# Will this change to a Trainium2 kernel pass its check?

The kernel runs 3 model parts in a row (pythia, gemma, granited) on the 8 cores of one Trainium2 chip. It is written with Tile and Bass and kept as a source tree under src/, which a build step joins into one file. The check builds it, runs it in the instruction-level simulator with the race detector on, and compares the outputs with a reference. The source before the change passes.

## The change

~~~diff
--- a/src/common/exchange.py
+++ b/src/common/exchange.py
@@ -12,6 +12,7 @@
     buffers: dict
     arrivals: int
     counted: bool = False
+    wait: bool = False
     @property
     def slots(self):
         return self.arrivals + (IN_FLIGHT if self.counted else 0)
@@ -21,9 +22,9 @@
         self.sent = []
         self.seen = []
         self.windows = 0
-    def open(self, name, buffers, slots, counted=False):
+    def open(self, name, buffers, slots, counted=False, wait=False):
         self.windows += 1
-        return Window(self, name, buffers, slots, counted)
+        return Window(self, name, buffers, slots, counted, wait)
     def settle(self, left=0):
         while len(self.sent) > left:
             self.wait_sent(0)
@@ -36,13 +37,20 @@
         window.cc.wait_inc(slot, n, acquire_for_writing=[source], block_collective=True)
         window.free_sent.append(slot)
 class Window:
-    def __init__(self, exchange, name, buffers, slots, counted):
+    def __init__(self, exchange, name, buffers, slots, counted, wait):
         self.exchange, self.counted = exchange, counted
         every = [b[:] for b in buffers]
         sems = RING if exchange.windows == 1 else slots
-        with exchange.tc.collective(replica_groups=GROUP, sems=sems, shared_outs=every, stream=name) as cc:
-            cc.wait_entry_barrier(synchronizes=every)
-        self.cc, self.free, self.free_sent = cc, list(cc.sems)[-slots:], []
+        self.block = exchange.tc.collective(replica_groups=GROUP, sems=sems, shared_outs=every, stream=name)
+        self.cc = self.block.__enter__()
+        self.free, self.free_sent = list(self.cc.sems)[-slots:], []
+        if wait:
+            self.cc.wait_entry_barrier(synchronizes=every)
+            self.close()
+    def close(self):
+        if self.block:
+            self.block.__exit__(None, None, None)
+            self.block = None
     def slot(self):
         return self.free.pop(0)
     def sent_slot(self):
@@ -59,6 +67,7 @@
         inc = self.cc.remote_dma_broadcast_einops(
             out, in_, remote_sem=recv, local_sem=sent, sizes=sizes or None, **{form: pattern}
         )
+        self.close()
         self.exchange.seen.append(self.cc.wait_inc(recv, inc, acquire=[out]).ins)
         if self.counted:
             n = self.exchange.nc.gpsimd.remote_dma_broadcast_local_sem_inc
--- a/src/common/program.py
+++ b/src/common/program.py
@@ -48,5 +48,5 @@
         for buffer, (area, shape) in spec.buffers.items():
             self.t[buffer] = self.shelf(area).tile(buffer, shape, BF16, align=DMA_ALIGN)
         tiles = [*(self.t[buffer] for buffer in spec.buffers), *others]
-        setattr(self, name, self.exchange.open(f"{self.owner}_{name}", tiles, spec.slots, spec.counted))
+        setattr(self, name, self.exchange.open(f"{self.owner}_{name}", tiles, spec.slots, spec.counted, spec.wait))
 
--- a/src/gemma/loads.py
+++ b/src/gemma/loads.py
@@ -66,7 +66,7 @@
     yield gains(L)
     for g, tiles in enumerate(GATE_UP):
         for n in range(len(tiles)):
-            yield gate_up(L, g, n, per=(1, 2, 4)[g], pace=(6, 3, 6)[g])
+            yield gate_up(L, g, n, per=(1, 2, 5)[g], pace=3 if (g, n) == (1, 0) else 6)
     for late in range(2):
         for n in range(CORES // 2):
             yield w_down(L, late, n)
--- a/src/gemma/plan.py
+++ b/src/gemma/plan.py
@@ -19,7 +19,8 @@
     "w_gu0a": area(0, 9, "p_outb", "r0c"),
     "w_gu0b": area(9, 9, "p_outb", "r0c"),
     "w_gu0c": area(18, 9, "p_outb", "r0c"),
-    "w_gu1": area(28.5, 27, "p_tail", "r0e"),
+    "w_gu1a": area(28.5, 13.5, "p_tail", "r0e"),
+    "w_gu1b": area(42, 13.5, "p_tail", "r0e"),
     "w_gu2a": area(127.5, 7.5, "p_tail", "r1d"),
     "w_gu2b": area(142.5, 4.5, "p_tail", "r1d"),
     "w_gu2c": area(135, 7.5, "g_attn", "r1d"),
@@ -71,7 +72,7 @@
     "short_beside": banks(3, 1, "g_d0", "r2e"),
 }
 GATE_UP = (
-    ((0, 6, "w_gu0a"), (6, 12, "w_gu0b"), (12, 18, "w_gu0c")), ((0, 18, "w_gu1"),),
+    ((0, 6, "w_gu0a"), (6, 12, "w_gu0b"), (12, 18, "w_gu0c")), ((0, 9, "w_gu1a"), (9, 18, "w_gu1b")),
     ((0, 5, "w_gu2a"), (5, 8, "w_gu2b"), (8, 13, "w_gu2c"), (13, 18, "w_gu2d")),
 )
 SCRATCH = {
@@ -85,7 +86,7 @@
     "pair": Spec({
         "kv_all": ("kv_all", [P, NCH, 2, 2, TC]),
         "x_rows": ("x_rows", [P, NCH, DS]),
-    }, arrivals=2 * NCH, counted=True),
+    }, arrivals=2 * NCH, counted=True, wait=True),
     "rows": Spec({
         "recv_o0": ("recv_o0", [P, CORES, DS]),
         "h2T0": ("h2T0", [P, 1, CORES, DS]),
--- a/src/gemma/stage_attention.py
+++ b/src/gemma/stage_attention.py
@@ -20,11 +20,11 @@
     "load": lambda L: L.loads.some(1),
 }
 STEPS = """
-load rows tq0 qe0 tx10 xe10 tx11 xe11 tx12 xe12 k1 rk0 v1 tk0 ke0 kve1 kvx1 s0 th0 qa1 mm0 ex0 xr0 xr1 xr2 pn0 tp0 pe0 q1 a0 me0
+load load load load rows tq0 qe0 tx10 xe10 tx11 xe11 tx12 xe12 k1 rk0 v1 tk0 ke0 kve1 kvx1 s0 th0 qa1 mm0 ex0 xr0 xr1 xr2 pn0 tp0 pe0 q1 a0 me0
 rs2 rp2 rq1 o00 od00 o01 oc01 o02 od02 o03 oc03 px00 o04 od04 o05 oc05 o06 od06 o07 oc07 px01 add_one_to_gains
 tx20 xe20 tx21 xe21 tx22 xe22 enter_j tx30 xe30 k2 tx31 xe31 v2 kve2 kvx2 sq3 tx32 xe32 xr3 enter_k rk1 tq1 qe1 qa2 tk1 ke1
-q2 rq2 k3 ap0 ya0 yg0 rs3 rp3 v3 kve3 kvx3 ts0 ra0 rb0 s1 th1 x10 yc0 tq2 qe2 qa3 mm1 ex1 tz0 rc0 rd0 q3 rq3 enter_o h0
-th20 he0 hx0 late rk2 tk2 ke2 pn1 tp1 pe1 tq3 qe3 s2 th2 a1 me1 mm2 ex2 o10 od10 o11 oc11 o12 od12 o13 oc13 px10 pn2 tp2 pe2
+q2 rq2 k3 ap0 ya0 yg0 rs3 rp3 v3 kve3 kvx3 ts0 ra0 rb0 s1 th1 x10 yc0 tq2 qe2 qa3 mm1 ex1 rk2 q3 tz0 rc0 rd0 tk2 ke2 pn1 tp1 pe1 h0
+th20 he0 hx0 rq3 enter_o late tq3 qe3 s2 th2 a1 me1 mm2 ex2 o10 od10 o11 oc11 o12 od12 o13 oc13 px10 pn2 tp2 pe2
 o14 od14 o15 oc15 a2 me2 o16 od16 o17 oc17 px11 rk3 tk3 ke3 o20 od20 o21 oc21 o22 od22 o23 oc23 px20
 o24 od24 o25 oc25 o26 od26 o27 oc27 px21 s3 th3 mm3 ex3 pn3
 enter_mid w0 load_third g0 tp3 pe3 u0 gm0 a3 me3 w1 g1 ap1 ya1 yg1 u1 gm1 ts1 ra1 rb1 x11 yc1 o30 od30 o31 oc31 tz1 rc1 rd1
@@ -34,8 +34,10 @@
 """
 LAST = ("ts ra rb x1 yc", "tz rc rd h", "th2 he hx")
 def last_norms(L, n):
-    for name in LAST[n].split():
+    for name in LAST[n].split() if n < 3 else ():
         TABLE[name](L, NCH - 1)
+    if n == 3:
+        L.exchange.settle_key(("x1t", NCH - 1))
 def enter_j(L):
     for c in range(3):
         L.exchange.settle_key(("x_rows", c))
@@ -45,10 +47,10 @@
     L.arena.enter("g_k")
 def enter_o(L):
     L.arena.enter("g_o")
-    L.loads.until("gate_up23")
 def load_third(L):
-    section = L.loads.until("w_down00")
+    section = L.loads.until("gate_up23")
     L.stream.hold_section(section, L.h2_arrived, "leave the DMA engines to the exchanges of the first chunk")
+    L.loads.until("w_down00")
 def enter_mid(L):
     for c in range(NCH):
         L.exchange.settle_key(("kv", c))
--- a/src/granited/plan.py
+++ b/src/granited/plan.py
@@ -47,6 +47,6 @@
         yield name, (f"gathered{n}", shape)
 WINDOWS = {
     "gathers0": Spec(dict(gathered(0, "mix xm hid xa")), 11, counted=True),
-    "gathers1": Spec(dict(gathered(1, "last")), 4, counted=True),
+    "gathers1": Spec(dict(gathered(1, "last")), 4, counted=True, wait=True),
 }
 
--- a/src/granited/stage_decoder.py
+++ b/src/granited/stage_decoder.py
@@ -9,8 +9,8 @@
 from src.granited.residual import Residual, first_x
 LN_EXP, TANH = "natural_log_exp_and_others", "gelu_apprx_tanh_and_others"
 INPUT = (
-    "D00 Z0 D01 X00 g_d1 L2 D02 Z1 D03 X01 g_d2 L3 Z2 rope D04 D05 X02 g_d3 D06 D07 X03 P g_rows L4 keys0 keys1 keys2 keys3 "
-    "r0a L1 U00 S0 U01 G0 N0 F0 P r0s V00 V01 M0 U10 U11 G1 V10 V11 M1 U20 U21 G2 begin first Y0"
+    "D00 Z0 D01 X00 g_d1 L2 D02 Z1 D03 X01 g_d2 L3 Z2 rope D04 D05 X02 g_d3 Z3 D06 D07 X03 g_rows keys0 keys1 keys2 keys3 "
+    "r0a U00 S0 U01 G0 N0 F0 P r0s V00 V01 M0 U10 U11 G1 V10 V11 M1 U20 U21 G2 begin first loads_behind L5 Y0"
 )
 ORDERS = (
     "kv q score r0b open0 L3 soft V20 turn mix r0c L1 tanh V21 M2 U30 U31 G3 V30 input out "
--- a/src/pythia/stage_out.py
+++ b/src/pythia/stage_out.py
@@ -6,7 +6,7 @@
 from src.pythia.config import D, HW, MIX_TILES, NT
 from src.pythia.plan import REGIONS, SPLIT
 SCRIPT = (
-    "m0 s0 m1 s1 r0 g0 gain m2 s2 r1 g1 early m3 half s3 r2 g2 m4 load s4 r3 g3 m5 load s5 r4 g4 m6 s6 r5 g5 m7 s7 m8 s8 m9 s9 tail load load load r6 g6 "
+    "m0 s0 m1 s1 r0 g0 gain m2 s2 r1 g1 early m3 half s3 r2 g2 m4 load s4 r3 g3 m5 load s5 r4 g4 m6 s6 r5 g5 m7 s7 m8 s8 m9 s9 tail load r6 g6 "
     "tx00 tx01 xe00 xe01 sq0 tx02 xe02 rs0 rp0 k0 v0 kve0 kvx0 sq1 exp qa0 q0 sq2 r7 g7 rq0 rs1 rp1 r8 r9 g9"
 )
 def load_residual(L):
~~~

## Review

The change alters the entry barrier of collective windows, splits the tile w_gu1, moves loads in three stages and reorders scripts. First question: how does src/common/exchange.py open, close and count a window before the change, and who adds semaphores to its free lists?

~~~text
$ cat -n src/common/exchange.py | sed -n '1,80p'
1	from typing import NamedTuple
2	import concourse.bass as bass
3	from concourse.libnrt import PhysicalAddress, get_dma_mask_from_physical, logical_to_physical_core_id
4	from src.common.names import CORES, ENG, GROUP
5	from src.common.order import no_dep
6	GATHER = "R p f -> S p R f"
7	SCATTER = "R p S f -> S p R f"
8	RING = 64
9	IN_FLIGHT = 6
10	DMA_ENGINES = 16
11	class Spec(NamedTuple):
12	    buffers: dict
13	    arrivals: int
14	    counted: bool = False
15	    @property
16	    def slots(self):
17	        return self.arrivals + (IN_FLIGHT if self.counted else 0)
18	class Exchange:
19	    def __init__(self, tc):
20	        self.tc, self.nc = tc, tc.nc
21	        self.sent = []
22	        self.seen = []
23	        self.windows = 0
24	    def open(self, name, buffers, slots, counted=False):
25	        self.windows += 1
26	        return Window(self, name, buffers, slots, counted)
27	    def settle(self, left=0):
28	        while len(self.sent) > left:
29	            self.wait_sent(0)
30	    def settle_key(self, key):
31	        for i in reversed(range(len(self.sent))):
32	            if self.sent[i][4] == key:
33	                self.wait_sent(i)
34	    def wait_sent(self, i):
35	        window, slot, n, source, _ = self.sent.pop(i)
36	        window.cc.wait_inc(slot, n, acquire_for_writing=[source], block_collective=True)
37	        window.free_sent.append(slot)
38	class Window:
39	    def __init__(self, exchange, name, buffers, slots, counted):
40	        self.exchange, self.counted = exchange, counted
41	        every = [b[:] for b in buffers]
42	        sems = RING if exchange.windows == 1 else slots
43	        with exchange.tc.collective(replica_groups=GROUP, sems=sems, shared_outs=every, stream=name) as cc:
44	            cc.wait_entry_barrier(synchronizes=every)
45	        self.cc, self.free, self.free_sent = cc, list(cc.sems)[-slots:], []
46	    def slot(self):
47	        return self.free.pop(0)
48	    def sent_slot(self):
49	        if not self.counted:
50	            return None
51	        self.exchange.settle(IN_FLIGHT - 1)
52	        return self.free_sent.pop() if self.free_sent else self.slot()
53	    def gather(self, out, in_, pattern, key=None, **sizes):
54	        self._broadcast("repeat", out, in_, pattern, key, sizes)
55	    def scatter(self, out, in_, pattern, key=None, **sizes):
56	        self._broadcast("rearrange", out, in_, pattern, key, sizes)
57	    def _broadcast(self, form, out, in_, pattern, key, sizes):
58	        sent, recv = self.sent_slot(), self.slot()
59	        inc = self.cc.remote_dma_broadcast_einops(
60	            out, in_, remote_sem=recv, local_sem=sent, sizes=sizes or None, **{form: pattern}
61	        )
62	        self.exchange.seen.append(self.cc.wait_inc(recv, inc, acquire=[out]).ins)
63	        if self.counted:
64	            n = self.exchange.nc.gpsimd.remote_dma_broadcast_local_sem_inc
65	            self.exchange.sent.append((self, sent, n, in_, key))
66	        else:
67	            self.exchange.seen.append(self.cc.last_trigger.ins)
68	    def send(self, moves_of, engines, out, source, arrivals, key=None):
69	        sent, recv = self.sent_slot(), self.slot()
70	        ends = set()
71	        for arm in self.exchange.tc.SwitchCoreId([ENG.Pool], n=128):
72	            rank = arm.logical % CORES
73	            moves = moves_of(rank)
74	            self.cc.remote_dma_fused(transfers_to(arm, moves, recv.sem, engines), local_sem=sent)
75	            ends.add(len(moves) * engines)
76	            if arrivals(rank):
77	                self.cc.wait_inc(recv, arrivals(rank), acquire=[out])
78	        (end,) = ends
79	        self.exchange.sent.append((self, sent, end, source, key))
80	    def to_pair(self, halves, mine, key=None):
~~~

The lines showed that each window enters a collective, waits on an entry barrier over every buffer and exits it at once; free slots come from cc.sems and wait_sent. What is the full step table and order of src/gemma/stage_attention.py?

~~~text
$ cat -n src/gemma/stage_attention.py | sed -n '1,80p'
1	from src.common.names import BF16, P
2	from src.common.order import run_script
3	from src.gemma import attention, oproj, qkv
4	from src.gemma import stage_up as up
5	from src.gemma.config import MJ, NCH, TC
6	from src.gemma.stage_down import open_first
7	from src.gemma.tables import add_one_to_gains, alloc_rows, take_x_rows
8	TABLE = {
9	    "sq": qkv.step_sq, "rs": qkv.step_rs, "rp": qkv.step_rp, "tx": qkv.step_tx, "xe": qkv.step_xe, "k": qkv.step_k,
10	    "v": qkv.step_v, "kve": qkv.step_kve, "kvx": qkv.step_kvx, "rk": qkv.step_rk, "qa": qkv.step_qa,
11	    "q": qkv.step_q, "rq": qkv.step_rq, "tk": qkv.step_tk, "tq": qkv.step_tq, "ke": qkv.step_ke, "qe": qkv.step_qe,
12	    "s": attention.step_s, "th": attention.step_th, "mm": attention.step_mm, "ex": attention.step_ex,
13	    "pn": attention.step_pn, "tp": attention.step_tp, "pe": attention.step_pe, "a": attention.step_a,
14	    "me": attention.step_me, "o": oproj.step_o, "od": oproj.step_od, "oc": oproj.step_oc, "px": oproj.step_px,
15	    "ap": oproj.step_ap, "ya": oproj.step_ya, "yg": oproj.step_yg, "ts": oproj.step_ts, "ra": oproj.step_ra,
16	    "rb": oproj.step_rb, "x1": oproj.step_x1, "yc": oproj.step_yc, "tz": oproj.step_tz, "rc": oproj.step_rc,
17	    "rd": oproj.step_rd, "h": oproj.step_h, "th2": oproj.step_th2, "he": oproj.step_he, "hx": oproj.step_hx,
18	    "w": up.step_w, "u": up.step_u, "g": up.step_g, "gm": up.step_gm,
19	    "add_one_to_gains": add_one_to_gains, "xr": take_x_rows, "rows": lambda L: L.open_window("rows"), "late": lambda L: L.open_window("late"),
20	    "load": lambda L: L.loads.some(1),
21	}
22	STEPS = """
23	load rows tq0 qe0 tx10 xe10 tx11 xe11 tx12 xe12 k1 rk0 v1 tk0 ke0 kve1 kvx1 s0 th0 qa1 mm0 ex0 xr0 xr1 xr2 pn0 tp0 pe0 q1 a0 me0
24	rs2 rp2 rq1 o00 od00 o01 oc01 o02 od02 o03 oc03 px00 o04 od04 o05 oc05 o06 od06 o07 oc07 px01 add_one_to_gains
25	tx20 xe20 tx21 xe21 tx22 xe22 enter_j tx30 xe30 k2 tx31 xe31 v2 kve2 kvx2 sq3 tx32 xe32 xr3 enter_k rk1 tq1 qe1 qa2 tk1 ke1
26	q2 rq2 k3 ap0 ya0 yg0 rs3 rp3 v3 kve3 kvx3 ts0 ra0 rb0 s1 th1 x10 yc0 tq2 qe2 qa3 mm1 ex1 tz0 rc0 rd0 q3 rq3 enter_o h0
27	th20 he0 hx0 late rk2 tk2 ke2 pn1 tp1 pe1 tq3 qe3 s2 th2 a1 me1 mm2 ex2 o10 od10 o11 oc11 o12 od12 o13 oc13 px10 pn2 tp2 pe2
28	o14 od14 o15 oc15 a2 me2 o16 od16 o17 oc17 px11 rk3 tk3 ke3 o20 od20 o21 oc21 o22 od22 o23 oc23 px20
29	o24 od24 o25 oc25 o26 od26 o27 oc27 px21 s3 th3 mm3 ex3 pn3
30	enter_mid w0 load_third g0 tp3 pe3 u0 gm0 a3 me3 w1 g1 ap1 ya1 yg1 u1 gm1 ts1 ra1 rb1 x11 yc1 o30 od30 o31 oc31 tz1 rc1 rd1
31	h1 o32 od32 o33 oc33 px30 th21 he1 hx1 o34 od34 o35 oc35 o36 od36 o37 oc37 px31 w2 g2 u2 gm2 w3 g3 ap2 ya2 yg2 enter_late
32	u3 gm3 ts2 ra2 rb2 x12 w4 g4 yc2 tz2 rc2 rd2 h2 u4 gm4 th22 he2 hx2 w5 g5 u5 gm5 early w6 g6 u6 gm6 w7 g7 u7 gm7
33	w8 g8 u8 gm8 ap3 enter_last ya3 yg3 open_end
34	"""
35	LAST = ("ts ra rb x1 yc", "tz rc rd h", "th2 he hx")
36	def last_norms(L, n):
37	    for name in LAST[n].split():
38	        TABLE[name](L, NCH - 1)
39	def enter_j(L):
40	    for c in range(3):
41	        L.exchange.settle_key(("x_rows", c))
42	    L.arena.enter("g_j")
43	def enter_k(L):
44	    L.exchange.settle_key(("x_rows", 3))
45	    L.arena.enter("g_k")
46	def enter_o(L):
47	    L.arena.enter("g_o")
48	    L.loads.until("gate_up23")
49	def load_third(L):
50	    section = L.loads.until("w_down00")
51	    L.stream.hold_section(section, L.h2_arrived, "leave the DMA engines to the exchanges of the first chunk")
52	def enter_mid(L):
53	    for c in range(NCH):
54	        L.exchange.settle_key(("kv", c))
55	    L.arena.enter("g_mid")
56	    L.hid = {0: L.place("hid0", [P, MJ, 1, TC], BF16)}
57	def enter_late(L):
58	    L.arena.enter("g_late")
59	    for key in ("w_down01", "w_down02"):
60	        L.loads.until(key)
61	def enter_last(L):
62	    for c in (2, 3):
63	        L.exchange.settle_key(("part_o", c))
64	    L.arena.enter("g_last")
65	    L.loads.until("w_down03")
66	TABLE.update({
67	    "warm": lambda L, n: L.consts.warm_up(L.acc([P, 512]), n), "enter_j": enter_j, "enter_k": enter_k, "enter_o": enter_o, "enter_mid": enter_mid, "load_third": load_third, "enter_late": enter_late,
68	    "enter_last": enter_last,
69	})
70	def first_steps(L, y0):
71	    L.x = y0
72	    step = lambda do: lambda *numbers: do(L, *numbers)
73	    steps = {name: step(TABLE[name]) for name in "tx xe sq rs rp k v kve kvx qa q rq".split()}
74	    return {**steps, "exp": lambda: L.nc.scalar.preload_act_table_set("exp_and_others")}
75	def run(L, others):
76	    alloc_rows(L)
77	    L.qT = L.place("qT", [P, 2, NCH, TC], BF16)
78	    L.kT = L.place("kT", [P, 2, NCH, TC], BF16)
79	    run_script(STEPS, {**TABLE, **others, "open_end": open_first}, L, nc=L.nc)
~~~

In the change, w_gu1 and its load pace change together with the script. Which lifetimes, regions and windows does src/gemma/plan.py set around w_gu1, kv_all and x_rows?

~~~text
$ cat -n src/gemma/plan.py | sed -n '1,80p'
1	from src.common.arena import area, banks
2	from src.common.exchange import Spec
3	from src.common.names import CORES, P
4	from src.gemma.config import DS, NCH, TC
5	AREAS = {
6	    "w_k": area(97.5, 4.5, "p_out", "g_k"),
7	    "w_v": area(102, 4.5, "p_out", "g_k"),
8	    "w_q": area(106.5, 9, "p_out", "g_k"),
9	    "w_o": area(115.5, 9, "p_out", "g_mid"),
10	    "rotary": area(124.5, 2, "p_out", "g_mid"),
11	    "gain_row": area(152.5, 4.5, "p_out", "p_outb"),
12	    "gain_a": area(157, 4.5, "p_out", "g_k"),
13	    "kv_all": area(161.5, 4, "p_out", "g_mid"),
14	    "mask": area(165.5, 0.75, "p_out", "g_o"),
15	    "tables": area(166.25, 3.25, "p_out", "g_d2"),
16	    "x_rows": area(169.5, 2.25, "p_out", "g_d2"),
17	    "sums": area(171.75, 2.75, "p_out", "r2e"),
18	    "xT_first": area(188.5, 4.5, "p_out", "p_tail"),
19	    "w_gu0a": area(0, 9, "p_outb", "r0c"),
20	    "w_gu0b": area(9, 9, "p_outb", "r0c"),
21	    "w_gu0c": area(18, 9, "p_outb", "r0c"),
22	    "w_gu1": area(28.5, 27, "p_tail", "r0e"),
23	    "w_gu2a": area(127.5, 7.5, "p_tail", "r1d"),
24	    "w_gu2b": area(142.5, 4.5, "p_tail", "r1d"),
25	    "w_gu2c": area(135, 7.5, "g_attn", "r1d"),
26	    "w_gu2d": area(58, 7.5, "g_o", "r1d"),
27	    "kv_mine": area(55.5, 2, "p_tail", "g_o"),
28	    "q_work": area(152.5, 4, "p_tail", "g_o"),
29	    "junk": area(147.5, 5, "p_tail", "g_k"),
30	    "xT": area(57.5, 9, "g_attn", "g_k"),
31	    "h2T0": area(66.5, 4.5, "g_attn", "g_last"),
32	    "h2T": area(77.5, 13.5, "g_o", "r1d"),
33	    "qT": area(71, 2, "g_attn", "g_o"),
34	    "kT": area(73, 2, "g_attn", "g_o"),
35	    "a_work": area(174.5, 14, "g_attn", "g_d2"),
36	    "recv_o0": area(193, 4.5, "g_attn", "g_mid"),
37	    "recv_o1": area(95.5, 4.5, "g_o", "g_mid"),
38	    "recv_o2": area(100, 4.5, "g_o", "g_mid"),
39	    "recv_o3": area(91, 4.5, "g_o", "g_late"),
40	    "part_o0": area(188.5, 4.5, "g_attn", "g_late"),
41	    "part_o1": area(106.5, 4.5, "g_o", "g_late"),
42	    "small": area(198.5, 8.25, "g_attn", "r2e"),
43	    "act0": area(147.5, 1, "g_mid", "g_last"),
44	    "act1": area(148.5, 1.5, "g_rows", "r1d"),
45	    "hid0": area(55.5, 2.25, "g_mid", "g_d3"),
46	    "hid1": area(95.5, 6.75, "g_rows", "r2e"),
47	    "w_down00": area(150.5, 10.25, "g_mid", "g_d0"),
48	    "w_down01": area(116, 10.25, "g_late", "g_d1"),
49	    "w_down02": area(95.5, 10.25, "g_late", "g_d2"),
50	    "w_down03": area(105.75, 10.25, "g_last", "g_d3"),
51	    "w_down10": area(36.5, 10.25, "r1a", "r2e"),
52	    "w_down11": area(127.5, 10.25, "r1e", "r2e"),
53	    "w_down12": area(137.75, 10.25, "r1e", "r2e"),
54	    "w_down13": area(77.5, 10.25, "r1e", "r2e"),
55	    "recv0": area(188.5, 4.5, "g_last", "r0a"),
56	    "recv1": area(46.75, 4.5, "r1b", "r2e"),
57	    "recv2": area(51.25, 4.5, "r1b", "r2e"),
58	    "recv3": area(91, 4.5, "r1b", "r2e"),
59	    "part0": area(193, 4.5, "g_d0", "r0a"),
60	    "part1": area(58, 4.5, "r1e", "r2e"),
61	    "o_mine": area(174.5, 2.25, "g_rows", "r2e"),
62	    "work": area(176.75, 3.5, "g_rows", "r2e"),
63	    "rows1": area(161.5, 4.5, "r2a", "r2e"),
64	    "rows2": area(62.5, 4.5, "r2a", "r2e"),
65	    "rows3": area(16, 4.5, "r2a", "r2e"),
66	    "acc": banks(0, 4, "p_out", "g_last"),
67	    "turned": banks(4, 2, "p_out", "g_last"),
68	    "short": banks(6, 2, "p_out", "g_last"),
69	    "acc_beside": banks(0, 2, "g_d0", "r2e"),
70	    "turned_beside": banks(2, 1, "g_d0", "r2e"),
71	    "short_beside": banks(3, 1, "g_d0", "r2e"),
72	}
73	GATE_UP = (
74	    ((0, 6, "w_gu0a"), (6, 12, "w_gu0b"), (12, 18, "w_gu0c")), ((0, 18, "w_gu1"),),
75	    ((0, 5, "w_gu2a"), (5, 8, "w_gu2b"), (8, 13, "w_gu2c"), (13, 18, "w_gu2d")),
76	)
77	SCRATCH = {
78	    "junk": {"junk": 1}, "q_work": {"by_cos": 1, "by_sin": 1, "rotated": 4},
79	    "a_work": {
80	        "s": 2, "prob": 2, "probT": 2, "mix_mine": 2, "yg": 2, "junk_y": 1, "h2": 1, "h2_left": 1, "x1t": 3,
~~~

The lines of stage_attention showed that its open_end step is open_first, imported from src/gemma/stage_down.py. Which windows open there, and which steps send and settle?

~~~text
$ cat -n src/gemma/stage_down.py | sed -n '1,80p'
1	from src.common.handover import Output
2	from src.common.names import ALU, BF16, CORES, F32, P
3	from src.common.norms import square_sum
4	from src.common.pe import accumulate, copy_in_turn
5	from src.gemma.config import DS, MJ, NCH, TC
6	from src.gemma.oproj import power, row_mean, row_sum
7	from src.gemma.stage_up import late_words
8	PARTS = 4
9	def project_down(L, c, b):
10	    nc = L.nc
11	    if b % 2 == 0:
12	        L.pieces += 1
13	        L.exchange.settle_key(("part", L.pieces - PARTS))
14	        L.part[c, b // 2] = L.pieces, L.place(f"part{min(c, 1)}", [P, 2, DS], BF16, bufs=PARTS)
15	    ps = L.acc([P, DS])
16	    columns = slice(b % 2 * DS, (b % 2 + 1) * DS)
17	    late, n = min(c, 1), max(c - 1, 0)
18	    accumulate(nc, ps[:], [(L.hid[late][:, k, n, :], L.w_down[late, b // 2][:, k, columns]) for k in range(MJ)])
19	    copy_in_turn(nc, b)(L.part[c, b // 2][1][:, b % 2, :], ps[:])
20	def exchange_piece(L, c, n):
21	    number, part = L.part[c, n]
22	    L.layout.scatter(L.end1 if c else L.end0, L.t[f"recv{c}"][:, 2 * n : 2 * n + 2, :], part[:], ("part", number))
23	def sum_rows(L, c):
24	    nc = L.nc
25	    L.ps_y2[c] = L.short([P, DS])
26	    L.layout.add_parts(L.ps_y2[c], L.t[f"recv{c}"])
27	    if c == 0:
28	        L.o_mine = L.place("o_mine", [P, NCH, DS], BF16)
29	    L.st_mine[2, c] = L.shelf("work").tile("ss2", [P, 1], F32, bufs=2)
30	    squares = L.shelf("work").tile("squares", [P, DS], BF16, bufs=2)
31	    square_sum(nc, squares[:], L.ps_y2[c][:], L.st_mine[2, c][:])
32	    L.y2[c] = L.shelf("work").tile("y2", [P, DS], F32, bufs=2)
33	    nc.vector.tensor_tensor(L.y2[c][:], L.ps_y2[c][:], L.gains[:, 2, :], ALU.mult)
34	def row_norm(L, c):
35	    total = row_sum(L, L.st_mine[2, c])
36	    r3 = L.shelf("work").tile("r3", [P, 1], F32, bufs=2)
37	    row_mean(L, r3, total)
38	    power(L, r3)
39	    L.nc.vector.scalar_tensor_tensor(
40	        L.o_mine[:, c, :], L.y2[c][:], r3[:], L.x1[:, c, :], ALU.mult, ALU.add
41	    )
42	def rows_at(L, c):
43	    return L.t[f"rows{c}"] if c else L.y.tiles[0]
44	def finish(L, c):
45	    if c:
46	        L.layout.send_to_root(L.end_rows, rows_at(L, c)[:], L.o_mine[:, c, :])
47	    else:
48	        L.layout.gather(L.end0, rows_at(L, c), L.o_mine[:, c, :])
49	def store(L, c):
50	    tile = rows_at(L, c)
51	    Output(L, [tile]).store(slice(c * TC, (c + 1) * TC), tile[:].rearrange("t b f -> t (b f)"))
52	def open_first(L):
53	    L.y = Output.place(L, ["y1"], [P, CORES, DS])
54	    L.open_window("end0", *L.y.tiles)
55	def begin(L):
56	    L.beside, L.pieces = "_beside", 0
57	def settle_parts(L):
58	    L.exchange.settle()
59	class Beside:
60	    def __init__(self, L, last_norms):
61	        self.L, self.last_norms = L, last_norms
62	    @property
63	    def y(self):
64	        return self.L.y
65	    def words(self):
66	        step = lambda do: lambda *numbers: do(self.L, *numbers)
67	        return {
68	            "D": step(project_down), "X": step(exchange_piece), "S": step(sum_rows), "N": step(row_norm),
69	            "F": step(finish), "Y": step(store), "P": step(settle_parts), "O": step(lambda L: L.open_window("end1")),
70	            "W": step(lambda L, n: L.loads.some(n)), "Z": step(self.last_norms), **late_words(step),
71	        }
72	    def place(self):
73	        return [self.L.tile(f"rows{c}", [P, CORES, DS], BF16, f"rows{c}") for c in range(1, NCH)]
74	    def use(self, window):
75	        self.L.end_rows = window
~~~

The change edits the INPUT order of src/granited/stage_decoder.py. What do the tokens P, Z, L, loads_behind, begin, first and open0 run, and in which order?

~~~text
$ cat -n src/granited/stage_decoder.py | sed -n '1,80p'
1	from src.common.handover import Output
2	from src.common.names import BF16
3	from src.common.order import behind, run_script, see_all
4	from src.common.pe import copy_in_turn, transposes
5	from src.granited.attend import mix, scores, softmax, turn
6	from src.granited.config import B, LAYERS
7	from src.granited.mlp import down_proj, gate_up, gather_hid, out_proj
8	from src.granited.project import alloc_keys, prep_keys, project_kv, project_q
9	from src.granited.residual import Residual, first_x
10	LN_EXP, TANH = "natural_log_exp_and_others", "gelu_apprx_tanh_and_others"
11	INPUT = (
12	    "D00 Z0 D01 X00 g_d1 L2 D02 Z1 D03 X01 g_d2 L3 Z2 rope D04 D05 X02 g_d3 D06 D07 X03 P g_rows L4 keys0 keys1 keys2 keys3 "
13	    "r0a L1 U00 S0 U01 G0 N0 F0 P r0s V00 V01 M0 U10 U11 G1 V10 V11 M1 U20 U21 G2 begin first Y0"
14	)
15	ORDERS = (
16	    "kv q score r0b open0 L3 soft V20 turn mix r0c L1 tanh V21 M2 U30 U31 G3 V30 input out "
17	    "r0d L8 V31 M3 U40 U41 G4 V40 V41 M4 gate_up silu r0e L6 U50 U51 G5 V50 V51 M5 U60 U61 G6 down send ahead "
18	    "next0 next1 next2 next3 V60 V61 M6",
19	    "r1a L6 W1 kv q score r1b L2 O soft U70 turn mix r1c L2 tanh U71 G7 V70 V71 M7 out r1d L2 U80 U81 G8 V80 V81 M8 "
20	    "gate_up silu r1e W1 L4 D10 D11 X10 D20 D21 X20 D30 D31 X30 down send ahead next0 next1 next2 next3",
21	    "r2a open1 W1 L2 kv q score r2b W1 L3 soft D12 turn mix tanh D13 X11 D22 D23 X21 D32 D33 X31 r2c L2 out "
22	    "D14 D15 X12 D24 D25 X22 D34 D35 X32 r2d gate_up silu D16 D17 X13 D26 D27 X23 D36 D37 X33 S1 N1 F1 "
23	    "r2e down last S2 N2 F2 S3 N3 F3 stores_behind Y1 Y2 Y3",
24	)
25	def begin(L, y):
26	    L.nc.scalar.preload_act_table_set(LN_EXP)
27	    L.tables.take_x(y)
28	    L.residual = Residual(L)
29	def wait_behind(L, engine, inst):
30	    behind(L.tc, engine.nop().ins, inst.ins, "leave the DMA engines to the gather")
31	def open_window(L, n, before):
32	    L.open_window(f"gathers{n}", *(before.place() if n else ()))
33	    if n:
34	        before.use(L.gathers1)
35	def out(L, l):
36	    L.x = L.residual.send("xm", out_proj(L, l))[:]
37	def send(L, l):
38	    L.x = L.residual.send("xa", L.y)[:]
39	def ahead(L):
40	    alloc_keys(L)
41	    L.nc.scalar.preload_act_table_set(LN_EXP)
42	def run(L, before):
43	    for l, order in enumerate((INPUT + " " + ORDERS[0], *ORDERS[1:])):
44	        names = [f"r{l}{part}" for part in "abcde"] + "g_d1 g_d2 g_d3 g_rows r0s".split()
45	        stages = {name: (lambda stage: lambda: L.arena.enter(stage))(name) for name in names}
46	        run_script(order, {
47	            **stages, **before.words(), "L": lambda n: L.w.some(n),
48	            "loads_behind": lambda: wait_behind(L, L.nc.sync, L.arrived),
49	            "exchange_behind": lambda: wait_behind(L, L.nc.gpsimd, L.arrived),
50	            "stores_behind": lambda: wait_behind(L, L.nc.sync, L.nc.gpsimd.nop()),
51	            "begin": lambda: begin(L, before.y), "open": lambda n: open_window(L, n, before),
52	            "w": lambda *digits: L.consts.warm_up(L.bank("warming"), int("".join(map(str, digits)))),
53	            "keys": lambda n: (n or alloc_keys(L), prep_keys(L, l, n)), "next": lambda n: prep_keys(L, l + 1, n),
54	            "rope": lambda: L.tables.rope(L.psum()), "first": lambda: first_x(L),
55	            "kv": lambda: project_kv(L, l), "q": lambda: project_q(L, l), "score": lambda: scores(L, l),
56	            "soft": lambda: softmax(L, l), "turn": lambda: turn(L, l), "mix": lambda: mix(L, l),
57	            "tanh": lambda: L.nc.scalar.preload_act_table_set(TANH), "input": lambda: L.residual.load(L.tables.x_own),
58	            "out": lambda: out(L, l), "gate_up": lambda: gate_up(L, l), "silu": lambda: gather_hid(L, l),
59	            "ahead": lambda: ahead(L), "down": lambda: down_proj(L, l), "send": lambda: send(L, l),
60	            "last": lambda: last(L, L.residual.last(L.y)),
61	        }, nc=L.nc)
62	    see_all(L.tc, L.nc.sync, [*L.stream.seen, *L.exchange.seen])
63	    y = Output(L, [L.t["last"]])
64	    y.store(slice(None), y.tiles[0][:].rearrange("b r n -> b (r n)"), by_all=True, queue=L.nc.scalar)
65	    L.exchange.settle()
66	def last(L, res):
67	    nc = L.nc
68	    o = L.small("osb", [B, 128, 2], BF16)
69	    for t in range(2):
70	        ps = L.ring("products", [B, 128], BF16)
71	        transposes(nc, [(ps[:], res[:, 32 * t : 32 * t + 32])], L.ident[:])
72	        copy_in_turn(nc, t + 1)(o[:, :, t], ps[:])
73	    L.gather("last", o[:].rearrange("b q t -> b (q t)"), "o")
~~~

Hazards: h0 before enter_o; part0 and x1t sources without P; L.arrived; the held section gate_up23. With the change, no P settles part0 and x1t before g_rows; Z3 settles x1t of chunk 3, a send settles the oldest entries beyond five, and the next P comes behind F0. Which granited tiles lie on 174.5 to 197.5, and from which stage?

~~~text
$ cat -n src/granited/plan.py | sed -n '1,55p'
1	from src.common.arena import area, banks
2	from src.common.exchange import Spec
3	from src.common.names import CORES, P
4	from src.granited.config import B
5	AREAS = {
6	    "gathered0": area(166.25, 5, "r0b", "r2e"),
7	    "gathered1": area(102.5, 4, "r2a", "r2e"),
8	    "table32": area(76.25, 0.75, "g_mid", "r2e"),
9	    "consts": area(71, 5.25, "g_mid", "r2e"),
10	    "kt": area(180.25, 8.25, "g_d3", "r2a"),
11	    "small": area(188.5, 8.5, "r0s", "r2e"),
12	    "products": banks(4, 4, "g_d0", "r2e"),
13	    "keys": banks(4, 4, "g_d0", "r2e"),
14	    "warming": banks(0, 1, "r1a", "r2e"),
15	}
16	PAGES = {
17	    "g_d1": {0: "k0 150.5 k1 154.5"},
18	    "g_d2": {0: "kv 118.5 q0 122.5 q1 66.5"},
19	    "g_rows": {0: "v0 102.5 v1 106.5 o0 110.5 o1 114.5"},
20	    "r0a": {0: "gu0 150.5"},
21	    "r0b": {0: "gu1 118.5 d0 161.5 d1 66.5"},
22	    "r0c": {0: "gu2 102.5"},
23	    "r0d": {0: "gu3 0 d2 8 d3 12", 1: "k0 16 k1 20 kv 24 q0 110.5 q1 114.5"},
24	    "r0e": {1: "v0 150.5 v1 154.5 o0 118.5 o1 122.5 gu0 102.5 gu1 0"},
25	    "r1a": {1: "gu2 8 gu3 16 d0 161.5 d1 66.5 d2 28.5 d3 32.5"},
26	    "r1b": {2: "k0 110.5 k1 114.5"},
27	    "r1c": {2: "kv 150.5 q0 154.5"},
28	    "r1d": {2: "q1 118.5 v0 122.5"},
29	    "r1e": {2: "v1 24 o0 0 o1 4 gu0 8"},
30	    "r2a": {2: "gu1 110.5 gu2 28.5"},
31	    "r2b": {2: "gu3 150.5 d0 106.5 d1 118.5"},
32	    "r2c": {2: "d2 122.5 d3 24"},
33	}
34	LAST_USE = {"kv": "a", "q": "a", "v": "b", "o": "c", "gu": "d", "d": "e"}
35	def pages(stage):
36	    for l, words in PAGES[stage].items():
37	        words = words.split()
38	        yield from ((l, key, float(at)) for key, at in zip(words[::2], words[1::2]))
39	for stage in PAGES:
40	    for l, key, at in pages(stage):
41	        tag = key.rstrip("0123456789")
42	        last = (f"r{l - 1}e" if l else "g_rows") if tag == "k" else f"r{l}{LAST_USE[tag]}"
43	        AREAS[f"{key}_{l}"] = area(at, 8 if tag == "gu" else 4, stage, last)
44	def gathered(n, names):
45	    for name in names.split():
46	        shape = [B, CORES, 256] if name == "last" else [P, CORES, 4 * B if name == "hid" else 2 * B]
47	        yield name, (f"gathered{n}", shape)
48	WINDOWS = {
49	    "gathers0": Spec(dict(gathered(0, "mix xm hid xa")), 11, counted=True),
50	    "gathers1": Spec(dict(gathered(1, "last")), 4, counted=True),
51	}
~~~

The lines showed that kt lies on 180.25 to 188.5 from g_d3 while a_work ends at g_d2. The table of stage_attention takes the steps he and hx from src/gemma/oproj.py. Does a step settle the x1t sends of chunks 0, 1 and 2 by key, or do they stay open until P, which the change removes ahead of g_rows?

~~~text
$ cat -n src/gemma/oproj.py | sed -n '76,100p'
76	def step_th2(L, c):
77	    tp = L.ps_h[c] = L.turned([P, 2, P])
78	    transposes(L.nc, [(tp[:, j, :], L.h2[c][:, j * P : (j + 1) * P]) for j in range(2)], L.ident[:])
79	    left = L.ps_left[c] = L.short([P, 2, ROWS])
80	    for m in range(2):
81	        product(L.nc, left[:, m, :], L.h2_left[c][:, m].rearrange("p b f -> p (b f)"), L.layout.row_of[:])
82	def step_he(L, c):
83	    L.exchange.settle_key(("x1t", c - 3))
84	    L.x1t[c] = L.scratch("x1t", [P, DS], BF16)
85	    L.nc.scalar.copy(L.x1t[c][:, : 2 * P], L.ps_h[c][:].rearrange("p j t -> p (j t)"))
86	    L.x1t_ready[c] = L.nc.scalar.copy(
87	        L.x1t[c][:, 2 * P :], L.ps_left[c][:].rearrange("p m i -> p (m i)")
88	    )
89	def step_hx(L, c):
90	    out = L.h2T[:, c - 1] if c else L.h2T0[:, 0]
91	    (L.late if c else L.rows).gather(out, L.x1t[c][:], GATHER, ("x1t", c))
92	def h2_tile(L, k, late):
93	    b, j = divmod(k, 2)
94	    at_ = ROWS * (CORES * j + b) if k < 2 * CORES else 2 * P + ROWS * (k - 2 * CORES)
95	    return (L.h2T if late else L.h2T0)[:, :, :, at_ : at_ + ROWS]
~~~

The lines showed that only x1t of chunk c-3 is settled in step_he; counting with IN_FLIGHT of 6, enter_last leaves x1t 1 and 2 open and Z3 settles x1t 3 alone. Where is kt placed and filled, and where is arrived set?

~~~text
$ grep -rnE 'arrived\b|"kt"|\bkt\b|settle\(|settle_key\(|def alloc_keys|def scratch|SCRATCH|def first_x|hold_section' src
src/gemma/layer.py:6:from src.gemma.plan import SCRATCH, WINDOWS
src/gemma/layer.py:17:    def scratch(self, tag, shape, dtype):
src/gemma/layer.py:18:        ((area, bufs),) = ((area, tags[tag]) for area, tags in SCRATCH.items() if tag in tags)
src/gemma/plan.py:77:SCRATCH = {
src/gemma/stage_attention.py:41:        L.exchange.settle_key(("x_rows", c))
src/gemma/stage_attention.py:44:    L.exchange.settle_key(("x_rows", 3))
src/gemma/stage_attention.py:51:    L.stream.hold_section(section, L.h2_arrived, "leave the DMA engines to the exchanges of the first chunk")
src/gemma/stage_attention.py:54:        L.exchange.settle_key(("kv", c))
src/gemma/stage_attention.py:63:        L.exchange.settle_key(("part_o", c))
src/gemma/stage_down.py:13:        L.exchange.settle_key(("part", L.pieces - PARTS))
src/gemma/stage_down.py:58:    L.exchange.settle()
src/gemma/stage_up.py:27:        L.h2_arrived = L.nc.tensor.nop()
src/gemma/oproj.py:14:        L.exchange.settle_key(("part_o", c - 2))
src/gemma/oproj.py:83:    L.exchange.settle_key(("x1t", c - 3))
src/common/stream.py:29:    def hold_section(self, section, inst, why):
src/common/columns.py:53:        columns.L.exchange.settle_key(("columns_part", self.n - 3))
src/common/columns.py:70:            L.exchange.settle_key(("columns_mine", self.n % 3))
src/common/exchange.py:27:    def settle(self, left=0):
src/common/exchange.py:30:    def settle_key(self, key):
src/common/exchange.py:51:        self.exchange.settle(IN_FLIGHT - 1)
src/granited/layer.py:10:        self.arrived = None
src/granited/layer.py:20:        self.exchange.settle_key(tag)
src/granited/mlp.py:23:            L.arrived = nc.tensor.nop()
src/granited/mlp.py:42:            L.arrived = L.nc.tensor.nop()
src/granited/project.py:7:def alloc_keys(L):
src/granited/project.py:8:    L.kt = L.place("kt", [128, 16, KTW], BF16)
src/granited/project.py:11:    dst = L.kt[:, :, 0:KV].rearrange("p b (h s) -> p b h s", s=32)
src/granited/project.py:35:    L.arrived = nc.tensor.nop()
src/granited/project.py:40:    nc, c, kt, kvs = L.nc, L.tables, L.kt, L.kvs
src/granited/project.py:75:        lambda s, h: (kt[s, :, KV : KV + 1], kr[s, 64 + 16 * h : 80 + 16 * h].unsqueeze(2)),
src/granited/plan.py:10:    "kt": area(180.25, 8.25, "g_d3", "r2a"),
src/granited/attend.py:8:    block = lambda i, j: (L.tables.qpad[:, j, 32 * i : 32 * i + 32], L.kt[:, 4 * j + i, 0 : KV + 1])
src/granited/stage_decoder.py:48:            "loads_behind": lambda: wait_behind(L, L.nc.sync, L.arrived),
src/granited/stage_decoder.py:49:            "exchange_behind": lambda: wait_behind(L, L.nc.gpsimd, L.arrived),
src/granited/stage_decoder.py:65:    L.exchange.settle()
src/granited/residual.py:41:def first_x(L):
src/granited/residual.py:45:        L.arrived = L.arrived if j else L.nc.tensor.nop()
~~~

The lines of src/gemma/plan.py listed x1t with 3 buffers ninth among the scratch names of a_work. How does the shelf in src/common/arena.py turn that list into offsets, so that x1t's bytes can be compared with kt's?

~~~text
$ cat -n src/common/arena.py | sed -n '75,125p'
75	    def shelf(self, area):
76	        if area not in self.shelves:
77	            self.shelves[area] = Shelf(self, area)
78	        return self.shelves[area]
79	class Shelf:
80	    def __init__(self, places, area):
81	        self.places, self.area, self.end, self.names = places, area, 0, {}
82	        self.start = places.arena.areas[places.owner, area].start
83	    def tile(self, name, shape, dtype, bufs=1, align=32):
84	        if name not in self.names:
85	            at = -(-(self.start + self.end) // align) * align - self.start
86	            room = -(-size_of(shape, dtype) // 32) * 32
87	            self.names[name], self.end = (at, room, bufs), at + room * bufs
88	        at, room, count = self.names[name]
89	        assert size_of(shape, dtype) <= room and bufs == count, f"{name} had {room} bytes, {count} times"
90	        return self.places.place(self.area, shape, dtype, at, bufs)
~~~

The lines showed that a shelf puts each new name behind those placed before it, so x1t likely lies late in a_work; kt is placed by alloc_keys from keys0, on bytes from 180.25 KB; Z3 settles chunk 3 alone. The other waits then come at F0 or P. How does Tile treat a tile at an explicit offset whose bytes an earlier tile with a later use still holds?

~~~text
$ grep -rnE 'offset=|released tile|release.*last (use|access)|overlap.*(tile|slot)|(tile|slot).*overlap|after.*(its|the) slot|stale|use.after' docs
(library or docs, not printed)
~~~

The grep pointed to docs/trainium-docs/programming-models/02-tile.md, from line 48 on, for tiles at offsets. What does Tile do when a tile's bytes are written by an overlapping tile while a later traced use of the older tile, such as a send's wait_inc, still follows?

~~~text
$ cat -n docs/trainium-docs/programming-models/02-tile.md | sed -n '44,74p'
(library or docs, not printed)
~~~

The lines showed that a tile placed with offset= gets its first write only after the last use of those tiles that overlap it and were written before it; kt's first write at keys0 would then likely wait for the x1t waits traced at F0 and P. Does the guide say that such a later use can still be scheduled first?

~~~text
$ grep -rnE '[Dd]eadlock|last use|program order|trace order|reorder' docs/trainium-docs/programming-models/02-tile.md
(library or docs, not printed)
~~~

The kernel's scheduling mode was not read. Does the check stop on kt waiting for the x1t completions?

## Verdict

1. The change keeps wait_entry_barrier at open for windows with wait=True (pair, gathers1), leaves the other collectives open until their first broadcast, splits w_gu1, reorders steps, and removes P before g_rows. Z3 settles only ("x1t", 3).
2. The steps h0 to hx0, now ahead of enter_o, use a_work and h2T0, live from g_attn. That hazard is closed. The w_gu1 halves tile the old bytes with the same stages. That point is closed.
3. part0 lives through r0a; small follows at r0s, after P. That hazard is closed.
4. x1t weighs most. After enter_last x1t 1 and 2 stay sent. X00, X01, hx3, X02 and X03 never find more than five entries, so settle(5) pops neither. Formerly, without Z3, X03 found six entries and its settle(5) popped x1t 1, and P settled x1t 2 before g_rows. Now their waits are traced at F0 and P, behind keys0 to keys3, which write kt from 180.25 KB; the shelf places x1t likely inside those bytes. By 02-tile.md line 48, if the bytes overlap, kt's first write waits for x1t's last use, likely those later Pool waits. In a fixed written order, work ahead of F0 waits behind kt: likely a cycle.
5. Open: the scheduling mode, kt's engines, hold_section and L.arrived's queue.

Forecast: deadlock.

## The check

~~~text
tile_stack_pythia_gemma_granited.py: 50 modules, 2517 lines
E   concourse.bass_interp.DeadlockException: Deadlock detected!
E   Tile granited_kt_0_6114 (needed by I-6124, InstTensorCopy from src/granited/project.py:22) is waiting for a slot of tag 'granited_kt_0' (without tag= or offset=, a tile's tag is its name) of pool 'arena' (bufs=1); live tiles on the bytes of that tag's free slots: gemma_a_work_11936_5425, gemma_a_work_11936_5664.
E   Tile granited_keys_0_6157 (needed by I-6158, InstMatmult from src/common/pe.py:21) is waiting for a slot of tag 'granited_keys_0' (without tag= or offset=, a tile's tag is its name) of pool 'banks' (bufs=4); all of that tag's slots are held by granited_keys_0_6115, granited_keys_0_6125, granited_keys_0_6136, granited_keys_0_6146.
E   If the tiles on a line above must be live at the same time, raise bufs= for their tag or give some of them another tag.
E   If tiles on the same bytes must be live at the same time, give one of them other bytes, for example with offset= or a larger ring window.
Core 0 deadlocked waiting for tile slot granited_kt_0_6114 (space=SB, bytes=1081344, tag=Some("granited_kt_0_arena_95")) in I-6124
Core 0 deadlocked waiting for tile slot granited_kt_0_6114 (space=SB, bytes=1081344, tag=Some("granited_kt_0_arena_95")) in I-6134
Core 0 deadlocked waiting for tile slot granited_keys_0_6157 (space=PSUM, bytes=262144, tag=Some("granited_keys_0_banks_98")) in I-6158
(cores stuck: [0]; every core's waits and its program are in check.log)
1 failed
~~~

## Finding the cause

The build stops: granited_kt_0 waits for bytes held by two tiles gemma_a_work_11936, the offset that the scratch sizes give for x1t. The open question of hold_section and L.arrived's queue is not shown by this output. Does settling every remaining x1t send at Z3 let kt take its bytes?

The message names granited_kt_0 at src/granited/project.py:22, waiting for bytes of two live tiles gemma_a_work_11936. That offset is likely x1t's: it has three buffers of 576 bytes there. Z3 in last_norms (src/gemma/stage_attention.py) settles ("x1t", NCH - 1) alone. x1t 0 is done, while x1t 1 and 2 stay in exchange.sent: X00, X01, hx3, X02 and X03 each find at most five entries, and settle(IN_FLIGHT - 1) pops none. In the source before, X03 found six entries and settled x1t 1, and the removed P ahead of g_rows settled x1t 2. Now their waits are traced at F0 and P, behind keys0 to keys3, so kt cannot get its slot and the keys ring then fills. The change in INPUT from P to Z3 set it off.

~~~diff
--- a/src/gemma/stage_attention.py
+++ b/src/gemma/stage_attention.py
@@ -37,7 +37,8 @@
     for name in LAST[n].split() if n < 3 else ():
         TABLE[name](L, NCH - 1)
     if n == 3:
-        L.exchange.settle_key(("x1t", NCH - 1))
+        for c in range(1, NCH):
+            L.exchange.settle_key(("x1t", c))
 def enter_j(L):
     for c in range(3):
         L.exchange.settle_key(("x_rows", c))
~~~

With the waits of x1t 1, 2 and 3 traced at Z3, ahead of keys0, kt can take its bytes and the build likely gets past this point. The part sends stay open until P, ahead of r0s. The check likely passes; the held section and the delayed barrier waits remain the less certain parts.

~~~text
tile_stack_pythia_gemma_granited.py: 50 modules, 2518 lines
Relative error of output 0 in the simulator: 3.907e-03
Relative error of output 1 in the simulator: 6.517e-03
Relative error of output 2 in the simulator: 7.702e-03
1 passed
~~~

## Why

In the changed src/granited/stage_decoder.py, INPUT has no P ahead of g_rows, and Z3, through last_norms in src/gemma/stage_attention.py, settled only the x1t send of chunk 3. By the count of exchange.sent, the sends of chunks 1 and 2 stayed open there, and their waits were traced at F0 and P, behind keys0. Tile's scheduler stopped the build: granited_kt_0 lacked its slot while two tiles gemma_a_work_11936, likely x1t's, lived on those bytes. The sole later edit, settling chunks 1 to 3 at Z3, let the check pass; the runs do not separate chunk 1 from chunk 2. In these runs, the build failed with two x1t waits left behind keys0, where kt takes their bytes, and passed, as the source before did, with every x1t send settled ahead of it.

Read before the verdict: src/common/exchange.py:1-80, src/gemma/stage_attention.py:1-80, src/gemma/plan.py:1-80, src/gemma/stage_down.py:1-80, src/granited/stage_decoder.py:1-80, src/granited/plan.py:1-55, src/gemma/oproj.py:76-100, src/common/arena.py:75-125, docs/trainium-docs/programming-models/02-tile.md:44-74.
